# Will this change to a Trainium2 kernel pass its check?

The kernel runs 3 model parts in a row (nemotron, olmoe, olmo) on the 8 cores of one Trainium2 chip. It is written with Tile and Bass and kept as a source tree under src/, which a build step joins into one file. The check builds it, runs it in the instruction-level simulator with the race detector on, and compares the outputs with a reference. The source before the change passes.

## The change

~~~diff
--- a/src/common/arena.py
+++ b/src/common/arena.py
@@ -1,10 +1,12 @@
 from src.common.base import SIZE
+from src.common.stages import ORDER
 KB = 1024
 BANK = 2 * KB
 CONST = (0, 15 * KB)
 SCRATCH = (15 * KB, 8 * KB)
 ACTS = (23 * KB, 36 * KB)
 WEIGHTS = (59 * KB, 148 * KB)
+LENT = (23 * KB + 19200, 32768 - 19200, "OLMO_QKV")
 def width(shape, dtype):
     n = SIZE[dtype]
     for d in shape[1:]:
@@ -14,7 +16,8 @@
     def __init__(self, tc, sbuf, psum):
         self.tc, self.sbuf, self.psum = tc, sbuf, psum
         self.next_const, self.next_scratch = CONST[0], SCRATCH[0]
-        self.held = [(WEIGHTS[0], WEIGHTS[0] + WEIGHTS[1], -1)]
+        lent, size, stage = LENT
+        self.held = [(lent, lent + size, ORDER[stage]), (WEIGHTS[0], sum(WEIGHTS), -1)]
     def const(self, name, shape, dtype):
         at = self.next_const
         self.next_const += width(shape, dtype)
@@ -31,11 +34,11 @@
     def weight(self, name, shape, dtype, last, done):
         size, best = width(shape, dtype), None
         for i, (start, _, _) in enumerate(self.held):
-            j, free = i, -1
-            while j < len(self.held) and self.held[j][0] < start + size:
-                free = max(free, self.held[j][2])
+            j, end, free = i, start, -1
+            while j < len(self.held) and self.held[j][0] == end < start + size:
+                end, free = self.held[j][1], max(free, self.held[j][2])
                 j += 1
-            if self.held[j - 1][1] >= start + size and (best is None or free < best[0]):
+            if end >= start + size and (best is None or free < best[0]):
                 best = (free, start, i, j)
         free, start, i, j = best
         if free > done:
--- a/src/common/stages.py
+++ b/src/common/stages.py
@@ -3,6 +3,6 @@
 for _e in range(3):
     _NAMES += [f"MOE_GATE{_e + 1}", f"MOE_DOWN{_e}", f"MOE_UP{_e + 1}"]
 _NAMES += ["MOE_DOWN3"]
-_NAMES += ["OLMO_QKV", "OLMO_KEYS", "OLMO_VALUES", "OLMO_O", "OLMO_UP", "OLMO_DOWN"]
+_NAMES += ["OLMO_QKV", *(f"OLMO_{what}{i}" for what in ("KEYS", "VALUES") for i in range(4)), "OLMO_O", "OLMO_UP", "OLMO_DOWN"]
 ORDER = {name: i for i, name in enumerate(_NAMES)}
 
--- a/src/olmo/cache.py
+++ b/src/olmo/cache.py
@@ -7,7 +7,7 @@
 def loads(k, name, last):
     src = k.ins["olmo_" + name].rearrange("b h (s i) e -> (h s) b (i e)", i=BLOCKS)
     for i in range(PIECES):
-        k.stream.add(f"o_{name}{i}", src[:, i * N : (i + 1) * N, :], last)
+        k.stream.add(f"o_{name}{i}", src[:, i * N : (i + 1) * N, :], f"{last}{i}")
 def turn_keys(k, piece):
     nc, t, steps, banks = k.nc, k.stream[f"o_k_past{piece}"], [], [k.arena.bank(f"o_kt{piece}_{n}", [P, 2, BLOCKS * P], BF16, n) for n in range(4)]
     for n, i in enumerate(range(0, N, 2)):
--- a/src/olmo/layer.py
+++ b/src/olmo/layer.py
@@ -4,7 +4,7 @@
 from src.common.matmul import warm
 from src.olmo import attend, cache, final, mlp, oproj, plan, qkv
 from src.olmo.config import B, CHUNKS, HEADS, OWN, ROWS
-BESIDE_ATTENTION = "o_w_up1"
+BESIDE_ATTENTION = "o_w_up0"
 class State:
     pass
 def loads(k):
@@ -38,13 +38,14 @@
     attend.clear(k, s)
     for i in range(cache.PIECES):
         attend.scores(k, s, i)
-    k.stream.fill("OLMO_KEYS", BESIDE_ATTENTION)
+        k.stream.fill(f"OLMO_KEYS{i}", BESIDE_ATTENTION)
     attend.head_norms(k, s)
     attend.turn_scores(k, s)
     attend.softmax(k, s)
     attend.turn_probs(k, s)
     for i in range(cache.PIECES):
         attend.mix(k, s, i)
+        k.stream.fill(f"OLMO_VALUES{i}", BESIDE_ATTENTION)
     attend.send(k, s)
     warm(k, 60, 7)
     oproj.project(k, s)
--- a/src/olmo/plan.py
+++ b/src/olmo/plan.py
@@ -2,6 +2,6 @@
 PROBS, PROBS_BF, PROBS_T, NEW, MIX, PAY, RSTD = 5120, 7168, 8192, 3072, 3456, 3648, 3840
 X2, X2_BF, SILU, HID, SEND = 9216, 12288, 13824, 14592, 15360
 SQUARE2, GAINED, OWN = 16896, 17088, 17472
-MIX_ALL, Y_ALL, RECV, LAST = 23424, 24960, 26624, 28160
-ROWS, OUT = 29696, 19328
+MIX_ALL, Y_ALL, RECV, LAST = 9216, 17664, 5120, 6656
+ROWS, OUT = 13824, 9216
 
~~~

## Review

The change lends activation bytes to the weight allocator, splits two stages into eight and moves several offsets. What does the arena do with held regions, and how does it order reuse?

~~~text
$ cat -n src/common/arena.py | sed -n '1,75p'
1	from src.common.base import SIZE
2	KB = 1024
3	BANK = 2 * KB
4	CONST = (0, 15 * KB)
5	SCRATCH = (15 * KB, 8 * KB)
6	ACTS = (23 * KB, 36 * KB)
7	WEIGHTS = (59 * KB, 148 * KB)
8	def width(shape, dtype):
9	    n = SIZE[dtype]
10	    for d in shape[1:]:
11	        n *= d
12	    return -(-n // 32) * 32
13	class Arena:
14	    def __init__(self, tc, sbuf, psum):
15	        self.tc, self.sbuf, self.psum = tc, sbuf, psum
16	        self.next_const, self.next_scratch = CONST[0], SCRATCH[0]
17	        self.held = [(WEIGHTS[0], WEIGHTS[0] + WEIGHTS[1], -1)]
18	    def const(self, name, shape, dtype):
19	        at = self.next_const
20	        self.next_const += width(shape, dtype)
21	        assert self.next_const <= CONST[0] + CONST[1], name
22	        return self.sbuf.tile(shape, dtype, name=name, offset=at)
23	    def scratch(self, name, shape, dtype):
24	        size = width(shape, dtype)
25	        at = self.next_scratch if self.next_scratch + size <= SCRATCH[0] + SCRATCH[1] else SCRATCH[0]
26	        self.next_scratch = at + size
27	        return self.sbuf.tile(shape, dtype, name=name, offset=at)
28	    def act(self, name, shape, dtype, at):
29	        assert at % 32 == 0 and at + width(shape, dtype) <= ACTS[1], (name, at, width(shape, dtype))
30	        return self.sbuf.tile(shape, dtype, name=name, offset=ACTS[0] + at)
31	    def weight(self, name, shape, dtype, last, done):
32	        size, best = width(shape, dtype), None
33	        for i, (start, _, _) in enumerate(self.held):
34	            j, free = i, -1
35	            while j < len(self.held) and self.held[j][0] < start + size:
36	                free = max(free, self.held[j][2])
37	                j += 1
38	            if self.held[j - 1][1] >= start + size and (best is None or free < best[0]):
39	                best = (free, start, i, j)
40	        free, start, i, j = best
41	        if free > done:
42	            return None
43	        rest = [(start + size, self.held[j - 1][1], self.held[j - 1][2])] if self.held[j - 1][1] > start + size else []
44	        self.held[i:j] = [(start, start + size, last)] + rest
45	        return self.sbuf.tile(shape, dtype, name=name, offset=start)
46	    def bank(self, name, shape, dtype, bank):
47	        assert width(shape, dtype) <= BANK and 0 <= bank < 8, (name, shape)
48	        return self.psum.tile(shape, dtype, name=name, offset=bank * BANK)
~~~

Arena.weight, src/common/arena.py lines 31-45, gives a tile at a held range whose stage number is at most done, and leaves a remainder entry when that range reaches past the tile. Lines 28-30 place activations at 23 KB plus at. Which files does src hold, so that the readers of the stages, arena and plan can be located?

~~~text
$ wc -l src/*
    1 src/NAME
  206 src/build.py
   48 src/common/arena.py
   10 src/common/base.py
   50 src/common/consts.py
   33 src/common/exchange.py
   25 src/common/kernel.py
   17 src/common/matmul.py
   24 src/common/norms.py
   33 src/common/pipeline.py
   34 src/common/rope.py
    5 src/common/softmax.py
    7 src/common/stages.py
   31 src/common/stream.py
    8 src/main.py
   57 src/nemotron/attend.py
   13 src/nemotron/config.py
   28 src/nemotron/down.py
   65 src/nemotron/layer.py
   46 src/nemotron/ln.py
   65 src/nemotron/oproj.py
   15 src/nemotron/output.py
   16 src/nemotron/plan.py
   42 src/nemotron/qkv.py
   48 src/nemotron/up.py
   68 src/olmo/attend.py
   22 src/olmo/cache.py
   14 src/olmo/config.py
   35 src/olmo/final.py
   66 src/olmo/layer.py
   35 src/olmo/mlp.py
   38 src/olmo/oproj.py
    6 src/olmo/plan.py
   44 src/olmo/qkv.py
   35 src/olmoe/attend.py
   39 src/olmoe/combine.py
   14 src/olmoe/config.py
   37 src/olmoe/experts.py
   95 src/olmoe/layer.py
   50 src/olmoe/oproj.py
   12 src/olmoe/plan.py
   60 src/olmoe/qkv.py
   40 src/schedule.py
 1637 total
~~~

What order do the Olmo stages call fill in, and which tiles exist between them?

~~~text
$ cat -n src/olmo/layer.py | sed -n '1,66p'
1	from src.common.base import BF16, F32, P
2	from src.common.consts import Vectors, rotation, rows
3	from src.common.kernel import EXP_LN, SILU
4	from src.common.matmul import warm
5	from src.olmo import attend, cache, final, mlp, oproj, plan, qkv
6	from src.olmo.config import B, CHUNKS, HEADS, OWN, ROWS
7	BESIDE_ATTENTION = "o_w_up1"
8	class State:
9	    pass
10	def loads(k):
11	    qkv.loads(k)
12	    cache.loads(k, "k_past", "OLMO_KEYS")
13	    cache.loads(k, "v_past", "OLMO_VALUES")
14	    oproj.loads(k)
15	    mlp.loads(k)
16	def start(k):
17	    s = State()
18	    s.vec = Vectors(k, "o", [(n, rows(k.ins["olmo_" + n])) for n in ("g_qn", "g_kn", "g_a2", "g_m2")])
19	    s.angle_rows = qkv.angles(k)
20	    s.every = k.arena.const("o_every", [8, 2 * B], F32)
21	    s.turn = rotation(k, "o_turn", P // 2)
22	    return s
23	def prepare(k, s):
24	    s.vec.make(6)
25	    qkv.angle_columns(k, s)
26	def run(k, s, x, before, finish_before, store_rows):
27	    act, const = k.arena.act, k.arena.const
28	    s.x = x[:].rearrange("p r (j b) -> p j r b", j=OWN)
29	    s.every2 = const("o_every2", [8, B], F32)
30	    s.mix_all, s.y_all = act("o_mixg", [P, 8, HEADS * B], BF16, plan.MIX_ALL), act("o_yall", [P, 8, OWN * B], BF16, plan.Y_ALL)
31	    qkv.project(k, s)
32	    k.exchange.end()
33	    k.exchange.begin([before.out_all, s.mix_all, s.y_all, s.every2], 4)
34	    k.stream.fill("OLMO_QKV", BESIDE_ATTENTION)
35	    finish_before()
36	    before.send(k)
37	    attend.own_scores(k, s)
38	    attend.clear(k, s)
39	    for i in range(cache.PIECES):
40	        attend.scores(k, s, i)
41	    k.stream.fill("OLMO_KEYS", BESIDE_ATTENTION)
42	    attend.head_norms(k, s)
43	    attend.turn_scores(k, s)
44	    attend.softmax(k, s)
45	    attend.turn_probs(k, s)
46	    for i in range(cache.PIECES):
47	        attend.mix(k, s, i)
48	    attend.send(k, s)
49	    warm(k, 60, 7)
50	    oproj.project(k, s)
51	    warm(k, 60, 7)
52	    k.stream.hold(s.arrived)
53	    k.stream.fill("OLMO_O")
54	    store_rows()
55	    oproj.residual(k, s)
56	    k.exchange.end()
57	    s.recv, s.last = act("o_recv", [P, 8, CHUNKS * ROWS], BF16, plan.RECV), act("o_last", [P, 8, CHUNKS * ROWS], BF16, plan.LAST)
58	    k.exchange.begin([s.recv, s.last], 2)
59	    k.tables(SILU)
60	    mlp.hidden(k, s)
61	    k.tables(EXP_LN)
62	    mlp.down(k, s)
63	    warm(k, 20, 1)
64	    final.finish(k, s)
65	    k.exchange.end()
66	    final.output(k, s)
~~~

src/olmo/layer.py line 34 fills with OLMO_QKV before finish_before at line 35 and before.send at line 36, so hazard one: OLMoE tail tiles in bytes 19200-32767. Hazard two: mix_all, y_all, recv, last, rows and out overlapping live tiles. Which activations does src/olmo/attend.py place, and in what order of use?

~~~text
$ cat -n src/olmo/attend.py | sed -n '1,68p'
1	from src.common.base import ACT, ALU, AXIS, BF16, F32, P
2	from src.common.exchange import GATHER
3	from src.common.norms import over_cores, rsqrt
4	from src.olmo import cache, plan
5	from src.olmo.cache import BLOCKS
6	from src.olmo.config import B, D, EPS, HEADS, SCALE
7	HALF = P // HEADS
8	def own_scores(k, s):
9	    s.prod, s.ps = k.arena.act("o_prod", [P, HEADS, B], F32, plan.PROD), k.arena.bank("o_st", [P, BLOCKS, B, HEADS], F32, 3)
10	    k.nc.vector.tensor_tensor(out=s.prod[:], in0=s.q[:, 0:HEADS, :], in1=s.q[:, HEADS:, :], op=ALU.mult)
11	def scores(k, s, piece):
12	    one = lambda b, i: dict(out=s.ps[:, i, b, :], lhsT=cache.block(k, "k_past", b, i), rhs=s.q[:, 0:HEADS, b], start=True, stop=True)
13	    k.pipeline.stream([one(b, i) for b in cache.sequences(piece) for i in range(BLOCKS)], [s.ps, s.q, k.stream[f"o_k_past{piece}"]])
14	def turn_scores(k, s):
15	    nc, st = k.nc, k.arena.act("o_st32", [P, BLOCKS, B], F32, plan.SCORES_T)
16	    s.raw, s.new = k.arena.bank("o_raw", [B, BLOCKS, P], F32, 4), k.arena.bank("o_newps", [B, HEADS], F32, 5)
17	    for h, put in enumerate((nc.vector.tensor_copy, nc.scalar.copy)):
18	        rows = slice(h * HALF, (h + 1) * HALF)
19	        put(out=st[rows, :, :], in_=s.ps[rows, :, :, h])
20	        nc.tensor.matmul(s.new[:, h : h + 1], lhsT=s.prod[:, h, :], rhs=k.consts.ones32[:, 0:1], start=True, stop=True)
21	    for i in range(BLOCKS):
22	        nc.tensor.transpose(s.raw[:, i, :], st[:, i, :], k.consts.ident32[:])
23	def head_norms(k, s):
24	    s.norm, s.scale = k.arena.scratch("o_norm", [B, 2], F32), k.arena.scratch("o_scale", [B, 1], F32)
25	    over_cores(k, s.norm, s.every, k.arena.bank("o_normps", [B, 2], F32, 0))
26	    rsqrt(k, s.norm[:], s.norm[:], 1.0 / D, EPS)
27	    k.nc.vector.tensor_scalar(out=s.scale[:], in0=s.norm[:, 0:1], scalar1=SCALE, scalar2=None, op0=ALU.mult)
28	def softmax(k, s):
29	    nc, scratch = k.nc, k.arena.scratch
30	    new, top, shift, total, inv = (scratch(f"o_{n}", [B, HEADS], F32) for n in ("new", "top", "shift", "total", "inv"))
31	    past = s.raw[:].rearrange("b i (h s) -> b h i s", h=HEADS)
32	    p = k.arena.act("o_p", [B, HEADS, BLOCKS, HALF], F32, plan.PROBS)
33	    s.probs, s.prob_new = k.arena.act("o_pb", [B, BLOCKS, HEADS, HALF], BF16, plan.PROBS_BF), scratch("o_pn", [B, HEADS], BF16)
34	    nc.vector.tensor_reduce(out=top[:], in_=past, axis=AXIS.XY, op=ALU.max)
35	    nc.vector.tensor_scalar(out=new[:], in0=s.new[:], scalar1=s.norm[:, 1:2], scalar2=None, op0=ALU.mult)
36	    nc.vector.tensor_tensor(out=top[:], in0=top[:], in1=new[:], op=ALU.max)
37	    nc.vector.tensor_scalar(out=shift[:], in0=top[:], scalar1=s.scale[:], scalar2=-1.0, op0=ALU.mult, op1=ALU.mult)
38	    nc.vector.scalar_tensor_tensor(out=new[:], in0=new[:], scalar=s.scale[:], in1=shift[:], op0=ALU.mult, op1=ALU.add)
39	    for h in range(HEADS):
40	        nc.scalar.activation(out=p[:, h, :, :], in_=past[:, h, :, :], func=ACT.Exp, bias=shift[:, h : h + 1], scale=s.scale[:], accum_out=total[:, h : h + 1])
41	    nc.scalar.activation(out=new[:], in_=new[:], func=ACT.Exp)
42	    nc.vector.tensor_tensor(out=total[:], in0=total[:], in1=new[:], op=ALU.add)
43	    nc.vector.reciprocal(out=inv[:], in_=total[:])
44	    for h in range(HEADS):
45	        nc.vector.tensor_scalar(out=s.probs[:, :, h, :], in0=p[:, h, :, :], scalar1=inv[:, h : h + 1], scalar2=None, op0=ALU.mult)
46	    nc.vector.tensor_tensor(out=s.prob_new[:], in0=new[:], in1=inv[:], op=ALU.mult)
47	def clear(k, s):
48	    s.pt = k.arena.act("o_pt16", [P, BLOCKS, B, HEADS], BF16, plan.PROBS_T)
49	    k.nc.gpsimd.memset(s.pt[:], 0.0)
50	def turn_probs(k, s):
51	    nc, ident = k.nc, k.consts.ident
52	    tp, new = k.arena.bank("o_pt", [P, BLOCKS, B], BF16, 5), k.arena.bank("o_new", [P, HEADS, B], F32, 1)
53	    for i in range(BLOCKS):
54	        nc.tensor.transpose(tp[:, i, :], s.probs[:, i, :, :].rearrange("b h s -> b (h s)"), ident[:B, :B])
55	    for h in range(HEADS):
56	        nc.tensor.matmul(new[:, h, :], lhsT=s.prob_new[:, h : h + 1].to_broadcast([B, P]), rhs=ident[:B, :B], start=True, stop=True)
57	        rows = slice(h * HALF, (h + 1) * HALF)
58	        (nc.scalar.copy if h else nc.vector.tensor_copy)(out=s.pt[rows, :, :, h], in_=tp[rows, :, :])
59	    s.own = k.arena.act("o_new32", [P, HEADS, B], F32, plan.NEW)
60	    nc.vector.tensor_tensor(out=s.own[:], in0=new[:], in1=s.v[:], op=ALU.mult)
61	    s.ps = k.arena.bank("o_mix", [P, B, HEADS], F32, 2)
62	def mix(k, s, piece):
63	    one = lambda b, i: dict(out=s.ps[:, b, :], lhsT=cache.block(k, "v_past", b, i), rhs=s.pt[:, i, b, :], start=i == 0, stop=i == BLOCKS - 1)
64	    k.pipeline.stream([one(b, i) for b in cache.sequences(piece) for i in range(BLOCKS)], [s.ps, s.pt, k.stream[f"o_v_past{piece}"]])
65	def send(k, s):
66	    out = k.arena.act("o_mix16", [P, HEADS, B], BF16, plan.MIX)
67	    k.nc.vector.tensor_tensor(out=out[:], in0=s.ps[:].rearrange("p b h -> p h b"), in1=s.own[:], op=ALU.add)
68	    s.arrived = k.exchange.send(s.mix_all[:], out[:].rearrange("p h b -> p (h b)"), GATHER)
~~~

Hazard one needs the owner of before and finish_before. At which byte offsets do the OLMoE activations sit, against the lent range from 19200 to 32767?

~~~text
$ cat -n src/olmoe/plan.py | sed -n '1,12p'
1	SQUARE, GAINED = (3072, 0), (16224, 26624)
2	QK, TURN_TEMP, QR, V = 12288, 13312, 14336, 15360
3	KEY_ROW, SCORES = 15872, (16384, 16896)
4	PROBS, PROBS_BF, PROBS_T, MIX = (17408, 17920), (18432, 18688), (18944, 2048), (2304, 2560)
5	SEND_O, RECV_O, X2_ALL = (26624, 28672), (30720, 32768), (5120, 7168)
6	X2, PAY, X_OWN = 34816, (35840, 36096), 36352
7	RSTD, GATES = 9216, 9728
8	GATE, SILU, UPPED, HID = (12288, 14336), (16384, 17408), (26624, 28672), (30720, 31744)
9	SEND, RECV = (19328, 20864), (0, 1536)
10	Y = (34304, 34496)
11	Y_ALL = 32768
12	OWN_ROWS, OUT = 4096, 4608
~~~

The projection stage reads mix_all after the exchange. What does src/olmo/oproj.py place, read and write, and in which order?

~~~text
$ cat -n src/olmo/oproj.py | sed -n '1,38p'
1	from src.common.base import ACT, ALU, BF16, F32, P
2	from src.common.exchange import GATHER, GATHER_SUMS
3	from src.common.matmul import accumulate, spread
4	from src.common.norms import over_cores, row_sums, rsqrt
5	from src.olmo import plan
6	from src.olmo.config import B, CHUNKS, D, EPS, HEADS, OWN
7	def loads(k):
8	    k.stream.add("o_wo", k.ins["olmo_w_o"].rearrange("(c p) n -> p c n", p=P), "OLMO_O")
9	def project(k, s):
10	    nc, act, bank, const = k.nc, k.arena.act, k.arena.bank, k.arena.scratch
11	    ps = bank("o_o", [P, OWN, B], F32, 0)
12	    for m in range(OWN):
13	        accumulate(nc, ps[:, m, :], [(k.stream["o_wo"][:, c, m * P : (m + 1) * P], s.mix_all[:, c // HEADS, c % HEADS * B : (c % HEADS + 1) * B]) for c in range(CHUNKS)])
14	    pay, square = act("o_pay", [P, OWN, B], BF16, plan.PAY), const("o_y2", [P, OWN, B], BF16)
15	    nc.scalar.activation(out=square[:], in_=ps[:], func=ACT.Square)
16	    for m in range(OWN):
17	        nc.vector.tensor_scalar(out=pay[:, m, :], in0=ps[:, m, :], scalar1=s.vec["g_a2"][:, m : m + 1], scalar2=None, op0=ALU.mult)
18	    k.exchange.send(s.y_all[:], pay[:].rearrange("p m b -> p (m b)"), GATHER)
19	    sums, own = bank("o_sums2", [1, B], F32, 1), const("o_own2", [1, B], F32)
20	    row_sums(k, sums[:], [square[:, m, :] for m in range(OWN)])
21	    nc.vector.tensor_copy(out=own[:], in_=sums[:])
22	    s.arrived = k.exchange.send(s.every2[:], own[:], GATHER_SUMS)
23	def residual(k, s):
24	    nc, act, const = k.nc, k.arena.act, k.arena.scratch
25	    total, ps = const("o_total2", [B, 1], F32), k.arena.bank("o_rstd", [P, B], F32, 2)
26	    over_cores(k, total, s.every2, k.arena.bank("o_totps", [B, 1], F32, 3))
27	    rsqrt(k, total[:], total[:], 1.0 / D, EPS)
28	    spread(k, ps[:], total[:], B)
29	    rstd = act("o_rstdrow", [P, B], F32, plan.RSTD)
30	    nc.vector.tensor_copy(out=rstd[:], in_=ps[:])
31	    s.x2, s.x2_bf = act("o_x2", [P, CHUNKS, B], F32, plan.X2), act("o_x2b", [P, CHUNKS, B], BF16, plan.X2_BF)
32	    y, wide = s.y_all[:].rearrange("p r (m b) -> p (r m) b", m=OWN), rstd[:, None, :].to_broadcast([P, 8, B])
33	    halves = [(slice(j * 8, j * 8 + 8), s.x[:, j, :, :]) for j in range(2)]
34	    for rows, x in halves:
35	        nc.vector.tensor_tensor(out=s.x2[:, rows, :], in0=y[:, rows, :], in1=wide, op=ALU.mult)
36	        nc.vector.tensor_tensor(out=s.x2_bf[:, rows, :], in0=s.x2[:, rows, :], in1=x, op=ALU.add)
37	    for rows, x in halves:
38	        nc.vector.tensor_tensor(out=s.x2[:, rows, :], in0=s.x2[:, rows, :], in1=x, op=ALU.add)
~~~

src/olmo/layer.py line 55 places o_x2 at 9216 while mix_all, moved to 9216, is a shared output of the collective that ends at line 56; that is hazard three. What does src/olmo/mlp.py touch, and when?

~~~text
$ cat -n src/olmo/mlp.py | sed -n '1,35p'
1	from src.common.base import ACT, ALU, BF16, F32, P
2	from src.common.exchange import SCATTER
3	from src.common.pipeline import sum_of
4	from src.olmo import plan
5	from src.olmo.config import B, CHUNKS, ROWS, UP
6	HALVES = 2
7	def loads(k):
8	    for n in ("w_gate", "w_up", "w_down"):
9	        src = k.ins["olmo_" + n].rearrange("(c p) n -> p c n", p=P)
10	        step = src.shape[1] // HALVES
11	        for i in range(HALVES):
12	            k.stream.add(f"o_{n}{i}", src[:, i * step : (i + 1) * step, :], "OLMO_DOWN" if n == "w_down" else "OLMO_UP")
13	def _hidden(k, s, name, bank):
14	    ps = k.arena.bank(f"o_{name}_ps", [P, UP, B], F32, bank)
15	    for i in range(HALVES):
16	        w = k.stream[f"o_{name}{i}"]
17	        pairs = lambda m: [(w[:, c, m * P : (m + 1) * P], s.x2_bf[:, i * 8 + c, :]) for c in range(8)]
18	        k.pipeline.stream([how for m in range(UP) for how in sum_of(ps[:, m, :], pairs(m), i == 0 and m == 0, i == HALVES - 1)], [ps, w, s.x2_bf])
19	    return ps
20	def hidden(k, s):
21	    si, s.hid = k.arena.act("o_si", [P, UP, B], BF16, plan.SILU), k.arena.act("o_hid", [P, UP, B], BF16, plan.HID)
22	    k.nc.scalar.activation(out=si[:], in_=_hidden(k, s, "w_gate", 3)[:], func=ACT.Silu)
23	    k.nc.vector.tensor_tensor(out=s.hid[:], in0=si[:], in1=_hidden(k, s, "w_up", 4)[:], op=ALU.mult)
24	def down(k, s):
25	    nc, send = k.nc, k.arena.act("o_send", [P, 8, CHUNKS, ROWS], BF16, plan.SEND)
26	    banks, step = [k.arena.bank(f"o_d{q}", [P, 4, B], F32, (5, 6, 7, 0)[q]) for q in range(4)], UP // HALVES
27	    for i in range(HALVES):
28	        w = k.stream[f"o_w_down{i}"]
29	        pairs = lambda m: [(w[:, c, m * P : (m + 1) * P], s.hid[:, i * step + c, :]) for c in range(step)]
30	        for q, ps in enumerate(banks):
31	            k.pipeline.stream([how for m in range(4) for how in sum_of(ps[:, m, :], pairs(q * 4 + m), i == 0 and m == 0, i == HALVES - 1)], [ps, w, s.hid])
32	    for q, ps in enumerate(banks):
33	        dst, src = send[:, :, q * 4 : q * 4 + 4, :].rearrange("p s m t -> p m s t"), ps[:].rearrange("p m (s t) -> p m s t", t=ROWS)
34	        (nc.scalar.copy if q % 2 else nc.vector.tensor_copy)(out=dst, in_=src)
35	    k.exchange.send(s.recv[:], send[:].rearrange("p s m t -> p s (m t)"), SCATTER)
~~~

The MLP stage places o_si, o_hid and o_send at lines 21 and 25. For hazard one, what does the OLMoE tail place and in which exchange?

~~~text
$ cat -n src/olmoe/layer.py | sed -n '76,95p'
76	    k.tables(EXP_LN)
77	    k.exchange.end()
78	    combine.buffers(k, s)
79	    k.exchange.begin([*s.recv, s.y_all, next_sums], 4)
80	    for b in range(4):
81	        experts.down(k, s, EXPERTS - 1, b)
82	        combine.collect(k, s, 0, b)
83	    combine.scatter(k, s, 0)
84	    k.stream.fill(f"MOE_DOWN{EXPERTS - 1}")
85	    for b in range(4):
86	        combine.collect(k, s, 1, b)
87	    combine.scatter(k, s, 1)
88	    turn_keys(0)
89	    turn_keys(1)
90	    combine.fold(k, s, 0)
91	    turn_keys(2)
92	    turn_keys(3)
93	def finish(k, s):
94	    combine.fold(k, s, 1)
95	    combine.rows(k, s)
~~~

The OLMoE layer calls combine.buffers at its tail. Which tiles does combine place in the lent bytes, and which reads of them are last?

~~~text
$ cat -n src/olmoe/combine.py | sed -n '1,39p'
1	from src.common.base import ALU, BF16, F32, P
2	from src.common.exchange import GATHER, SCATTER
3	from src.common.matmul import accumulate
4	from src.olmoe import plan
5	from src.olmoe.config import OWN, T
6	NEXT = 48
7	PARTS = ((0, NEXT), (NEXT, T))
8	def collect(k, s, part, bank):
9	    (t0, t1), nc = PARTS[part], k.nc
10	    j, r = bank // 2, bank % 2 * 4
11	    dst = s.send[part][:, r : r + 4, j * (t1 - t0) : (j + 1) * (t1 - t0)]
12	    (nc.scalar.copy if bank % 2 else nc.vector.tensor_copy)(out=dst, in_=s.sums[bank][:, :, t0:t1])
13	def buffers(k, s):
14	    w, act = [OWN * (t1 - t0) for t0, t1 in PARTS], k.arena.act
15	    s.send = [act(f"e_send{n}", [P, 8, w[n]], BF16, plan.SEND[n]) for n in range(2)]
16	    s.recv = [act(f"e_recv{n}", [P, 8, w[n]], BF16, plan.RECV[n]) for n in range(2)]
17	    s.y_all = act("e_yall", [P, 8, w[0]], BF16, plan.Y_ALL)
18	def scatter(k, s, part):
19	    k.exchange.send(s.recv[part][:], s.send[part][:], SCATTER)
20	def fold(k, s, part):
21	    t0, t1 = PARTS[part]
22	    ps, y = k.arena.bank(f"e_fold{part}", [P, OWN, t1 - t0], F32, 4 + part), k.arena.act(f"e_yo{part}", [P, OWN, t1 - t0], BF16, plan.Y[part])
23	    accumulate(k.nc, ps[:].rearrange("p m t -> p (m t)"), [(k.consts.ident[:], s.recv[part][:, r, :]) for r in range(8)])
24	    k.nc.vector.tensor_tensor(out=y[:], in0=ps[:], in1=s.x2[:, :, t0:t1], op=ALU.add)
25	    s.y.append(y)
26	    if part == 0:
27	        s.arrived = k.exchange.send(s.y_all[:], y[:].rearrange("p m t -> p (m t)"), GATHER)
28	def rows(k, s):
29	    nc, act = k.nc, k.arena.act
30	    own, ps = act("e_own16", [P, OWN, T], BF16, plan.OWN_ROWS), k.arena.bank("e_out", [T, OWN, P], BF16, 7)
31	    for y, (t0, t1) in zip(s.y, PARTS):
32	        nc.scalar.copy(out=own[:, :, t0:t1], in_=y[:])
33	    for m in range(OWN):
34	        nc.tensor.transpose(ps[:, m, :], own[:, m, :], k.consts.ident[:])
35	    s.out = act("e_rows", [T, OWN * P], BF16, plan.OUT)
36	    nc.scalar.copy(out=s.out[:], in_=ps[:].rearrange("p m f -> p (m f)"))
37	def send(k, s):
38	    rows = s.out_all[:, :].rearrange("t (j r f) -> r t j f", r=8, j=OWN)
39	    k.exchange.to_first(s.out_all[:, :], lambda r: [(rows[r], s.out[:])])
~~~

The order across layers was not visible in the layer files. How does src/schedule.py interleave the three layers and the stream fills?

~~~text
$ cat -n src/schedule.py | sed -n '1,40p'
1	from src.common.kernel import EXP_LN, Kernel
2	from src.nemotron import down
3	from src.nemotron import layer as nemotron
4	from src.nemotron import output
5	from src.olmo import cache
6	from src.olmo import layer as olmo
7	from src.olmoe import combine, qkv
8	from src.olmoe import layer as olmoe
9	class Before:
10	    def __init__(self, state, send):
11	        self.out_all, self.arrived, self._send, self._state = state.out_all, state.arrived, send, state
12	    def send(self, k):
13	        self._send(k, self._state)
14	def store_rows(k, states):
15	    with k.tc.If(k.nc.sync.partition_id() == 0):
16	        for state, out in zip(states, k.outs):
17	            k.nc.sync.dma_start(out=out[:, :], in_=state.out_all[:, :])
18	def run(tc, ins, outs):
19	    with tc.sbuf_pool(name="plan", bufs=1) as sbuf, tc.psum_pool(name="banks", bufs=1) as psum, tc.manual_schedule():
20	        k = Kernel(tc, ins, outs, sbuf, psum)
21	        nemotron.loads(k)
22	        down.loads(k, range(3), parts=2)
23	        down.loads(k, range(3, 5))
24	        qkv.loads(k)
25	        down.loads(k, range(5, 8))
26	        olmoe.loads(k)
27	        olmo.loads(k)
28	        first = nemotron.start(k)
29	        k.stream.fill("START", nemotron.BESIDE_ATTENTION)
30	        k.tables(EXP_LN)
31	        second, third = olmoe.start(k), olmo.start(k)
32	        nemotron.run(k, first, second.every)
33	        olmoe.prepare(k, second)
34	        olmoe.begin(k, second, first.y_all)
35	        first.out_all = k.nc.dram_tensor("n_rows", outs[0].shape, outs[0].dtype)
36	        olmoe.run(k, second, Before(first, output.send), lambda: nemotron.finish(k, first), lambda piece: cache.turn_keys(k, piece), third.every)
37	        olmo.prepare(k, third)
38	        second.out_all = k.nc.dram_tensor("e_rows_all", outs[1].shape, outs[1].dtype)
39	        olmo.run(k, third, second.y_all, Before(second, combine.send), lambda: olmoe.finish(k, second), lambda: store_rows(k, (first, second)))
40	        assert k.stream.traced == len(k.stream.queue)
~~~

Hazard four: contiguous placement in Arena.weight may refuse a late load. Where do the docs describe tiles given an offset?

~~~text
$ grep -rnE 'offset=|overlap' docs
(library or docs, not printed)
~~~

The docs grep pointed to docs/trainium-docs/programming-models/02-tile.md lines 48-65 for tile offsets. What happens when an older tile on the same bytes is used later?

~~~text
$ cat -n docs/trainium-docs/programming-models/02-tile.md | sed -n '46,72p'
(library or docs, not printed)
~~~

02-tile.md lines 46-66 answer that a first write waits for the last use of earlier-written tiles on its bytes, and that reading one tile while writing a sharer deadlocks. Some Nemotron widths stay unprinted, so the exact packing is likely, not shown. The release code of the collective was not opened. Does the changed kernel pass build, race detector and comparison, with those points weighed as open?

## Verdict

1. The change lends bytes 19200-32767 to weights at OLMO_QKV, splits stages, moves tiles.
2. 02-tile.md line 48 orders a first write after the last use of earlier tiles on its bytes; this holds before and after.
3. Lent range: e_send (19328 up) is last read by scatter, olmoe layer.py 83-87, before the fill at olmo layer.py 34. Olmo tiles end at 17664+1536=19200. OLMoE's later tiles use 0-5119 and 32768 up.
4. mix_all (9216-10751) shares with o_x2: oproj.py 13 reads it before line 35 writes x2; x2 reads y_all at 17664, so no instruction mixes sharers. The collective's release code stays open, likely harmless.
5. recv and last (5120-8191) follow o_p and o_pb; begin is at layer.py 58. o_rows (13824-15359) follows SILU and HID.
6. Stages: scores(i) and mix(i) precede KEYS{i} and VALUES{i}, so waits point back.
7. Greatest risk: late 16384-byte loads lack room. They exceed the lent 13568 bytes. Nemotron widths are unprinted, so this is open but likely holds.

Forecast: passes.

## The check

~~~text
tile_stack_nemotron_olmoe_olmo.py: 41 modules, 1477 lines
Relative error of output 0 in the simulator: 5.372e-03
Relative error of output 1 in the simulator: 6.168e-03
Relative error of output 2 in the simulator: 7.955e-03
1 passed
~~~

## What the pass rests on

The check passed, outputs agreed and no race was reported, so the packing concern did not fire. The question now is whether safety rests on mix_all, not y_all, sharing bytes 9216-10751 with o_x2: does exchanging the two offsets stop the kernel?

The change lets o_x2 (9216-12287) lie over a gathered tile. This is safe because that tile is mix_all, whose last read, src/olmo/oproj.py line 13, comes before the first write of o_x2 at line 35. y_all stays apart at 17664, since line 35 reads it while it writes o_x2. With the two offsets exchanged, o_x2's first write must wait for the last use of y_all, which is in that same instruction and in the next one of the loop, so Tile's scheduler should find a cycle at the build.

~~~diff
--- a/src/olmo/plan.py
+++ b/src/olmo/plan.py
@@ -2,6 +2,6 @@
 PROBS, PROBS_BF, PROBS_T, NEW, MIX, PAY, RSTD = 5120, 7168, 8192, 3072, 3456, 3648, 3840
 X2, X2_BF, SILU, HID, SEND = 9216, 12288, 13824, 14592, 15360
 SQUARE2, GAINED, OWN = 16896, 17088, 17472
-MIX_ALL, Y_ALL, RECV, LAST = 9216, 17664, 5120, 6656
+MIX_ALL, Y_ALL, RECV, LAST = 17664, 9216, 5120, 6656
 ROWS, OUT = 13824, 9216
 
~~~

Deadlock is likely: the build should stop in Tile's scheduler, with o_x2's write at src/olmo/oproj.py line 35 waiting for the release of o_yall, which that same instruction reads.

~~~text
tile_stack_nemotron_olmoe_olmo.py: 41 modules, 1477 lines
E   concourse.bass_interp.DeadlockException: Deadlock detected!
E   Tile o_x2_6311 (needed by I-6313, InstTensorTensor from src/olmo/oproj.py:35) is waiting for a slot of tag 'offset=32768 bytes=3072 bufs=1 align_bytes=32' of pool 'plan' (bufs=1); live tiles on the bytes of that tag's free slots: o_yall_4904.
E   If tiles on the same bytes must be live at the same time, give one of them other bytes, for example with offset= or a larger ring window.
Core 0 deadlocked waiting for tile slot o_x2_6311 (space=SB, bytes=393216, tag=Some("offset=32768 bytes=3072 bufs=1 align_bytes=32_plan_95")) in I-6313
(cores stuck: [0]; every core's waits and its program are in check.log)
1 failed
~~~

## Why

In src/olmo/plan.py the change moves mix_all to offset 9216, where o_x2 also starts, and y_all to 17664. In src/olmo/oproj.py, line 13 reads mix_all before line 35 first writes o_x2, and line 35 reads y_all while writing o_x2. The changed kernel passed. With only the offsets of mix_all and y_all exchanged, Tile's scheduler stopped the build: o_x2, needed by line 35, waited for a slot whose bytes the live o_yall held. That bears out the choice of y_all's bytes. The runs do not isolate the lent weight range, the split stages or the other moved tiles, nor show whether any load used the lent range. In both passing versions y_all lay outside o_x2's bytes; where y_all shared them, while line 35 read one and wrote the other, the build deadlocked.

Read before the verdict: src/common/arena.py:1-75, src/olmo/layer.py:1-66, src/olmo/attend.py:1-68, src/olmoe/plan.py:1-12, src/olmo/oproj.py:1-38, src/olmo/mlp.py:1-35, src/olmoe/layer.py:76-95, src/olmoe/combine.py:1-39, src/schedule.py:1-40, docs/trainium-docs/programming-models/02-tile.md:46-72.
